# Will this change to a Trainium2 kernel pass its check?

The kernel runs 3 model parts in a row (whispd, granmoe, helium) on the 8 cores of one Trainium2 chip. It is written with Tile and Bass and kept as a source tree under src/, which a build step joins into one file. The check builds it, runs it in the instruction-level simulator with the race detector on, and compares the outputs with a reference. The source before the change passes.

## The change

~~~diff
--- a/src/granmoe/loads.py
+++ b/src/granmoe/loads.py
@@ -5,9 +5,8 @@
     rows = [(k.t.moe_gain_in[:, s : s + n], gain[f : f + 128 * n].rearrange("(p c) -> p c", c=n)) for s, f, n in BLOCKS]
     return rows + [(k.t.gates[:], k.ins["granmoe_gates"][:, :])]
 GATES = {
-    (0, "wg"): [("kv.in1", 8)],
-    (0, "wd"): [(f"heads2.{g}", 4) for g in range(4)],
-    (1, "wd"): [(f"y0.{r}", 2) for r in range(6)],
+    (1, "wg"): [*((f"heads2.{g}", 4) for g in range(4)), ("heads2.left", 16)],
+    (2, "wg"): [(f"y0.{r}", 2) for r in range(6)],
 }
 def weights(k):
     out = []
--- a/src/schedule.py
+++ b/src/schedule.py
@@ -8,72 +8,72 @@
 from src.helium import tokens as helium_tokens
 from src.whispd import cross_attn, cross_kv, cross_q, handover, loads, mlp, norms, out_proj, qkv, self_attn
 def emit(k):
-    every = loads.weights(k) + granmoe_loads.weights(k) + helium_loads.weights(k)
+    first, second = loads.weights(k)
+    every = first + second + granmoe_loads.weights(k) + helium_loads.weights(k)
     index = {load.name: i for i, load in enumerate(every)}
-    enter(k, every)
+    enter(k, every, len(first))
     whispd(k, index)
     granmoe(k, index)
     helium(k, index)
     settle(k)
-def enter(k, every):
+def enter(k, every, n):
     vectors.fetch(k, k.act, "gain", loads.group(k, "gain"))
     stream.issue(k, every[:1], 0)
+    vectors.fetch(k, k.sp, "kv", loads.group(k, "kv"))
+    stream.issue(k, every[1:n], 1)
     vectors.fetch(k, k.sp, "qkv", loads.group(k, "qkv"))
-    stream.issue(k, every[1:], 1)
+    stream.issue(k, every[n:], n)
     tables.logs(k)
     k.locate()
     consts.emit(k)
     exchange.meet(k)
-    for name in ("kv", "cross", "mlp"):
+    for name in ("cross", "mlp"):
         vectors.fetch(k, k.pool, name, loads.group(k, name))
     vectors.fetch(k, k.pool, "granmoe", granmoe_loads.vectors(k))
     vectors.fetch(k, k.pool, "helium", helium_loads.vectors(k))
+def source_tile(k, i, index):
+    cross_kv.keys(k, i, index)
+    cross_kv.values(k, i, index)
+    if i < cross_kv.OWN - 1:
+        cross_kv.turned(k, i + 1, index)
+        cross_kv.lifted(k, i + 1)
 def whispd(k, index):
     t = k.t
     k.pe.wait_ge(k.sem("consts.pool"), 1)
-    warm.spin(k, 46)
-    qkv.seed(k)
+    warm.spin(k, 36)
     norms.enter(k, index)
-    qkv.emit(k, index)
     cross_kv.turned(k, 0, index)
     cross_kv.lifted(k, 0)
+    source_tile(k, 0, index)
+    norms.turn_in(k)
+    cross_kv.copies(k, 0)
+    for i in (1, 2, 3):
+        source_tile(k, i, index)
+        cross_kv.copies(k, i)
+    cross_kv.piece(k, 0)
+    qkv.seed(k)
+    qkv.emit(k, index)
     self_attn.scores(k)
     self_attn.maxima(k)
-    cross_kv.keys(k, 0, index)
+    cross_kv.keys(k, 4, index)
     self_attn.shift(k)
-    cross_kv.values(k, 0, index)
+    cross_kv.values(k, 4, index)
     self_attn.mix(k)
-    cross_kv.turned(k, 1, index)
-    cross_kv.lifted(k, 1)
+    cross_kv.turned(k, 5, index)
     self_attn.turned(k)
     out_proj.gather(k, "heads", t.mix_t, t.mix_all, ("self.dve", 5))
-    cross_kv.copies(k, 0)
-    out_proj.seed_x(k, index)
-    for i in (1, 2):
-        cross_kv.keys(k, i, index)
-        cross_kv.values(k, i, index)
-        cross_kv.copies(k, i)
-        cross_kv.turned(k, i + 1, index)
-        cross_kv.lifted(k, i + 1)
-    cross_kv.turned(k, 4, index)
-    cross_kv.lifted(k, 4)
-    norms.other_gains(k)
-    cross_q.seed(k)
-    out_proj.project(k, "heads", index, "wo", t.mix_all)
-    for i in (3, 4):
-        cross_kv.keys(k, i, index)
-        cross_kv.values(k, i, index)
-    norms.before_cross(k)
-    cross_kv.copies(k, 3)
-    cross_kv.piece(k, 0)
-    cross_kv.turned(k, 5, index)
-    cross_q.emit(k, index)
     cross_kv.lifted(k, 5)
     cross_kv.copies(k, 4)
-    cross_kv.keys(k, 5, index)
-    cross_kv.values(k, 5, index)
-    cross_kv.copies(k, 5, by_act=True)
+    out_proj.seed_x(k, index)
+    source_tile(k, 5, index)
+    cross_kv.copies(k, 5)
     cross_kv.piece(k, 1)
+    cross_q.seed(k)
+    warm.spin(k, 16)
+    norms.other_gains(k)
+    out_proj.project(k, "heads", index, "wo", t.mix_all)
+    norms.before_cross(k)
+    cross_q.emit(k, index)
     out_proj.seed_bias(k)
     cross_attn.emit(k)
     cross_attn.finish(k)
--- a/src/whispd/cross_kv.py
+++ b/src/whispd/cross_kv.py
@@ -20,9 +20,7 @@
     t, ps, mem_t = k.t, k.ps[5 + i % 2], k.t.mem_t[:, i % 2]
     if i == 0:
         need(k, k.pe, index, "wck.0")
-        wait(k, k.pe, ("qkv.dve", 2), ("vec.kv", 48))
-    if i == 1:
-        wait(k, k.pe, ("self.dve", 4))
+        wait(k, k.pe, ("vec.kv", 32), ("consts.dve", 2))
     wait(k, k.pe, ("kv.out", max(3 * i - 3, 0)), ("kv.mem_t", i + 1))
     for n, (out, cols) in enumerate(pair_and_third(ps, 128)):
         row(k.pe, out, t.rows[0:1, B_CK + cols.start : B_CK + cols.stop], t.ones[0:1, 0:128], opens=n == 0)
--- a/src/whispd/cross_q.py
+++ b/src/whispd/cross_q.py
@@ -5,7 +5,7 @@
 from src.whispd.config import B_CQ, E
 from src.whispd.qkv import pair_and_third
 def seed(k):
-    wait(k, k.pe, ("vec.cross", 48))
+    wait(k, k.pe, ("vec.cross", 64))
     for i, (out, cols) in enumerate(pair_and_third(k.ps[4], 96)):
         row(k.pe, out, k.t.rows[0:1, B_CQ + cols.start : B_CQ + cols.stop], k.t.ones[0:1, 0:96], opens=i == 0)
 def emit(k, index):
--- a/src/whispd/loads.py
+++ b/src/whispd/loads.py
@@ -11,8 +11,8 @@
 GROUPS = {
     "gain": ("g_a", "b_a"),
     "qkv": ("b_q", "b_k", "b_v"),
-    "kv": ("b_ck", "b_cv", "b_o"),
-    "cross": ("g_c", "b_c", "b_cq"),
+    "kv": ("b_ck", "b_cv"),
+    "cross": ("b_o", "g_c", "b_c", "b_cq"),
     "mlp": ("b_co", "g_m", "b_m", "b_up", "b_down"),
 }
 def group(k, name):
@@ -24,19 +24,22 @@
     mem = k.ins["whispd_mem"].rearrange("(i p) d -> p i d", p=128)
     down = k.ins["whispd_w_down"].rearrange("(m p) n -> p m n", p=128)
     mem = [Load(f"mem.{i}", k.t.mem[:, 3 * i : 3 * i + 3, :], mem[:, 3 * i : 3 * i + 3, :]) for i in range(2)]
-    return [
+    first = [
         Load("x", k.t.x[:], k.ins["whispd_x"].rearrange("(p r) d -> r p d", p=2)),
-        *_rows(k, "wq", "w_q"),
-        *_rows(k, "wk", "w_k"),
-        *_rows(k, "wv", "w_v"),
         mem[0],
         *_rows(k, "wck", "w_ck"),
         *_rows(k, "wcv", "w_cv"),
         mem[1],
+    ]
+    heads = (*((f"heads.{g}", 4) for g in range(4)), ("heads.left", 16))
+    return first, [
+        *_rows(k, "wq", "w_q"),
+        *_rows(k, "wk", "w_k"),
+        *_rows(k, "wv", "w_v"),
         *_rows(k, "wo", "w_o", 2),
         *_rows(k, "wcq", "w_cq"),
-        *_rows(k, "wco", "w_co", 2),
-        *_rows(k, "wup", "w_up", 2, tuple((f"heads.{g}", 4) for g in range(4))),
+        *_rows(k, "wco", "w_co", 2, heads),
+        *_rows(k, "wup", "w_up", 2),
         *[Load(f"wdown.{i}", k.t.wdown[:, 3 * i : 3 * i + 3, :], down[:, 3 * i : 3 * i + 3, :]) for i in range(2)],
     ]
 
--- a/src/whispd/norms.py
+++ b/src/whispd/norms.py
@@ -15,10 +15,12 @@
     k.dve.tensor_copy(out=t.gains[:, 0:12], in_=t.gains_in[:, 0:12]).then_inc(k.sem("gains.dve"), 1)
     k.dve.wait_ge(k.sem("gains.dve"), 1)
     k.act.wait_ge(k.sem("gains.dve"), 1)
+def turn_in(k):
+    t = k.t
     ready = [[("ln_a.dve", 8 + 2 * i), ("consts.pool", 1)] for i in range(2)]
     prenorm.transposed(k, "ln_a", 2, _of(k, c.GAIN_A), _of(k, c.BIAS_A), 2, t.h_t, ready)
 def other_gains(k):
-    wait(k, k.dve, ("vec.cross", 48), ("vec.mlp", 80))
+    wait(k, k.dve, ("vec.cross", 64), ("vec.mlp", 80))
     k.dve.tensor_copy(out=k.t.gains[:, 12:36], in_=k.t.gains_in[:, 12:36]).then_inc(k.sem("gains.dve"), 1)
     k.dve.wait_ge(k.sem("gains.dve"), 2)
     k.act.wait_ge(k.sem("gains.dve"), 2)
--- a/src/whispd/out_proj.py
+++ b/src/whispd/out_proj.py
@@ -7,7 +7,7 @@
 HALVES = ((0, 0, 512), (1, 512, 768))
 def seed_x(k, index):
     need(k, k.pe, index, "x")
-    wait(k, k.pe, ("vec.kv", 48))
+    wait(k, k.pe, ("vec.cross", 64))
     x = k.t.x[:].rearrange("q p d -> q (p d)")
     for bank, lo, hi in HALVES:
         out = k.ps[bank][0:ROWS, 0 : hi - lo]
--- a/src/whispd/qkv.py
+++ b/src/whispd/qkv.py
@@ -1,33 +1,29 @@
 from src.common.kinds import ds
 from src.common.matmul import chain, row
 from src.common.order import wait
-from src.common.prenorm import ORDER, ready
 from src.common.stream import need
 from src.whispd.config import B_K, B_Q, B_V, E, ROWS
 def pair_and_third(bank, n):
     return ((bank[:, 0:n], slice(0, 2 * E)), (bank[0:E, n : 2 * n], slice(2 * E, 3 * E)))
 def seed(k):
     t, ps = k.t, k.ps
-    wait(k, k.pe, ("vec.qkv", 48), ("consts.dve", 2))
-    for bank, first in ((4, B_Q), (5, B_K)):
+    wait(k, k.pe, ("vec.qkv", 48), ("consts.dve", 2), ("ln_a.lo", 3), ("ln_a.hi", 3))
+    for bank, first in ((4, B_Q), (2, B_K)):
         for i, (out, cols) in enumerate(pair_and_third(ps[bank], 192)):
             row(k.pe, out, t.rows[0:1, first + cols.start : first + cols.stop], t.ones[0:1, 0:192], opens=i == 0)
     for j in range(2):
-        row(k.pe, ps[6][0:ROWS, j * 192 : j * 192 + 192], t.ones[0:1, 0:96], t.rows[0:1, B_V : B_V + 192], opens=j == 0)
+        row(k.pe, ps[3][0:ROWS, j * 192 : j * 192 + 192], t.ones[0:1, 0:96], t.rows[0:1, B_V : B_V + 192], opens=j == 0)
 def emit(k, index):
     t, ps, pe = k.t, k.ps, k.pe
     done = k.sem("qkv.pe")
-    for bank, name in ((4, "wq"), (5, "wk")):
+    for bank, name in ((4, "wq"), (2, "wk")):
         need(k, pe, index, name + ".0")
         for out, cols in pair_and_third(ps[bank], 192):
-            for c in ORDER:
-                if bank == 4 and cols.start == 0:
-                    ready(k, pe, "ln_a", c)
-                last = chain(pe, out, [(getattr(t, name)[:, c, cols], t.h_t[:, c, :])])
+            last = chain(pe, out, [(getattr(t, name)[:, c, cols], t.h_t[:, c, :]) for c in range(6)])
         last.then_inc(done, 1)
     need(k, pe, index, "wv.0")
     for j in range(2):
-        last = chain(pe, ps[6][0:ROWS, j * 192 : j * 192 + 192], [(t.h_t[:, c, j * 96 : j * 96 + 96], t.wv[:, c, :]) for c in range(6)])
+        last = chain(pe, ps[3][0:ROWS, j * 192 : j * 192 + 192], [(t.h_t[:, c, j * 96 : j * 96 + 96], t.wv[:, c, :]) for c in range(6)])
     last.then_inc(done, 1)
     copies(k)
 def copies(k):
@@ -38,8 +34,8 @@
     k.act.copy(out=t.queries[0:E, 0:3:2, :], in_=both[:, :, mine]).then_inc(act, 1)
     k.act.copy(out=t.queries[0:E, 1, :], in_=ps[4][E : 2 * E, mine]).then_inc(act, 1)
     k.dve.wait_ge(k.sem("qkv.pe"), 2)
-    k.dve.tensor_copy(out=t.keys[0:E, 0:3:2, :], in_=ps[5][0:E, 0:384].rearrange("e (h r) -> e h r", h=2)).then_inc(dve, 1)
-    k.dve.tensor_copy(out=t.keys[0:E, 1, :], in_=ps[5][E : 2 * E, 0:192]).then_inc(dve, 1)
+    k.dve.tensor_copy(out=t.keys[0:E, 0:3:2, :], in_=ps[2][0:E, 0:384].rearrange("e (h r) -> e h r", h=2)).then_inc(dve, 1)
+    k.dve.tensor_copy(out=t.keys[0:E, 1, :], in_=ps[2][E : 2 * E, 0:192]).then_inc(dve, 1)
     k.act.wait_ge(k.sem("qkv.pe"), 3)
-    k.act.copy(out=t.values[:, :, :, 0:E], in_=ps[6][0:ROWS, 0:384].rearrange("r (j h e) -> r j h e", j=2, h=3)).then_inc(act, 1)
+    k.act.copy(out=t.values[:, :, :, 0:E], in_=ps[3][0:ROWS, 0:384].rearrange("r (j h e) -> r j h e", j=2, h=3)).then_inc(act, 1)
 
--- a/src/whispd/self_attn.py
+++ b/src/whispd/self_attn.py
@@ -4,12 +4,12 @@
 from src.common.order import wait
 from src.common.transpose import turn
 from src.whispd.config import E, HEADS, ROWS, SCALE, WIDE
-SHIFTED = (4, 3)
+SHIFTED = (4, 2)
 def scores(k):
     t, ps, pe = k.t, k.ps, k.pe
     ident = t.ident[0:ROWS, 0:ROWS]
     wait(k, pe, ("consts.pool", 5), ("qkv.act", 2), ("qkv.dve", 2))
-    for bank, heads in ((2, (0, 1)), (3, (2,))):
+    for bank, heads in ((4, (0, 1)), (2, (2,))):
         n = len(heads)
         wide = t.mask[:, ds(k.at.pe_mask, 192)].rearrange("q (o r) -> q o r", o=1).broadcast_to([ROWS, n, 192])
         chain(pe, ps[bank][0:ROWS, 0 : n * 192].rearrange("q (h r) -> q h r", h=n), [(ident, wide)], opens=True)
@@ -20,15 +20,15 @@
     t, ps, pe = k.t, k.ps, k.pe
     done, dve = k.sem("self.pe"), k.sem("self.dve")
     k.dve.wait_ge(done, 1)
-    softmax.negated_max(k.dve, t.neg[:, 0:2], ps[2][0:ROWS, 0:384].rearrange("q (h r) -> q h r", h=2)).then_inc(dve, 1)
+    softmax.negated_max(k.dve, t.neg[:, 0:2], ps[4][0:ROWS, 0:384].rearrange("q (h r) -> q h r", h=2)).then_inc(dve, 1)
     k.dve.wait_ge(done, 2)
-    softmax.negated_max(k.dve, t.neg[:, 2:3], ps[3][0:ROWS, 0:192]).then_inc(dve, 1)
+    softmax.negated_max(k.dve, t.neg[:, 2:3], ps[2][0:ROWS, 0:192]).then_inc(dve, 1)
     wait(k, pe, ("qkv.act", 3), ("self.dve", 2))
     for h in range(HEADS):
-        last = softmax.max_row(pe, ps[6][E : E + 1, h * 96 : h * 96 + 96], t.neg[:, h : h + 1], t.ident)
+        last = softmax.max_row(pe, ps[3][E : E + 1, h * 96 : h * 96 + 96], t.neg[:, h : h + 1], t.ident)
     last.then_inc(done, 1)
     k.act.wait_ge(done, 3)
-    k.act.copy(out=t.queries[E : E + 1], in_=ps[6][E : E + 1, 0:288].rearrange("e (h q) -> e h q", h=3)).then_inc(k.sem("self.act"), 1)
+    k.act.copy(out=t.queries[E : E + 1], in_=ps[3][E : E + 1, 0:288].rearrange("e (h q) -> e h q", h=3)).then_inc(k.sem("self.act"), 1)
 def shift(k):
     t, ps, pe = k.t, k.ps, k.pe
     done = k.sem("self.pe")
@@ -50,15 +50,15 @@
     for j in range(2):
         wait(k, pe, ("self.act", 2 + j))
         for h in range(HEADS):
-            last = chain(pe, ps[6][0:ROWS, h * WIDE : h * WIDE + WIDE], [(t.probs[:, j, h * 96 : h * 96 + 96], t.values[:, j, h, :])], opens=j == 0 and h == 0)
+            last = chain(pe, ps[3][0:ROWS, h * WIDE : h * WIDE + WIDE], [(t.probs[:, j, h * 96 : h * 96 + 96], t.values[:, j, h, :])], opens=j == 0 and h == 0)
     last.then_inc(done, 1)
     k.dve.wait_ge(done, 6)
-    mixed = ps[6][0:ROWS, 0 : HEADS * WIDE].rearrange("q (h e) -> q h e", h=HEADS)
+    mixed = ps[3][0:ROWS, 0 : HEADS * WIDE].rearrange("q (h e) -> q h e", h=HEADS)
     softmax.divide(k.dve, t.mixed[:].rearrange("q (h e) -> q h e", h=HEADS), mixed, t.inverse[:], k.sem("self.dve"), 2)
 def turned(k):
     t, done = k.t, k.sem("self.pe")
     wait(k, k.pe, ("self.dve", 4))
-    turn(k.pe, [(k.pb[2][0:32, j * 96 : j * 96 + 96], t.mixed[:, j:192:6]) for j in range(6)], t.ident).then_inc(done, 1)
+    turn(k.pe, [(k.pb[4][0:32, j * 96 : j * 96 + 96], t.mixed[:, j:192:6]) for j in range(6)], t.ident).then_inc(done, 1)
     k.dve.wait_ge(done, 7)
-    k.dve.tensor_copy(out=t.mix_t[:], in_=k.pb[2][0:32, 0:576]).then_inc(k.sem("self.dve"), 1)
+    k.dve.tensor_copy(out=t.mix_t[:], in_=k.pb[4][0:32, 0:576]).then_inc(k.sem("self.dve"), 1)
 
~~~

## Review

The diff reorders cross_kv ahead of qkv and moves PSUM banks, the gates on weight loads and the vector groups. Which files does src/ hold, so that the two sides of each semaphore and bank can be found?

~~~text
$ wc -l src/*
    1 src/NAME
  206 src/build.py
   35 src/common/arena.py
   31 src/common/consts.py
   22 src/common/context.py
   53 src/common/exchange.py
   15 src/common/kinds.py
    9 src/common/matmul.py
    3 src/common/order.py
   14 src/common/plan.py
   58 src/common/prenorm.py
   20 src/common/routes.py
   14 src/common/softmax.py
   16 src/common/stream.py
    6 src/common/tables.py
    6 src/common/transpose.py
    7 src/common/vectors.py
    3 src/common/warm.py
   39 src/granmoe/combine.py
    9 src/granmoe/config.py
   59 src/granmoe/experts.py
   21 src/granmoe/loads.py
   34 src/granmoe/plan.py
   49 src/granmoe/tokens.py
   48 src/helium/attend.py
   34 src/helium/cache.py
   11 src/helium/config.py
   16 src/helium/fold.py
   22 src/helium/loads.py
   19 src/helium/output.py
   45 src/helium/plan.py
   31 src/helium/qkv.py
   23 src/helium/tokens.py
   24 src/main.py
  131 src/schedule.py
   13 src/whispd/config.py
   79 src/whispd/cross_attn.py
   50 src/whispd/cross_kv.py
   22 src/whispd/cross_q.py
   31 src/whispd/handover.py
   41 src/whispd/loads.py
   47 src/whispd/mlp.py
   28 src/whispd/norms.py
   31 src/whispd/out_proj.py
   60 src/whispd/plan.py
   44 src/whispd/qkv.py
   63 src/whispd/self_attn.py
 1643 total
~~~

The listing gave 1643 lines in all, over the three stage folders, src/common and the files directly under src/. In src/whispd/cross_kv.py, which PSUM banks, semaphores and counts do turned, lifted, keys, values, copies and piece use, and what does OWN equal?

~~~text
$ cat -n src/whispd/cross_kv.py | sed -n '1,50p'
1	from src.common import exchange
2	from src.common.matmul import chain, row
3	from src.common.order import wait
4	from src.common.stream import need
5	from src.common.transpose import turn
6	from src.whispd.config import B_CK, B_CV, E, HEADS
7	from src.whispd.qkv import pair_and_third
8	OWN = 6
9	PIECES = ((0, 4), (4, 6))
10	def turned(k, i, index):
11	    t = k.t
12	    need(k, k.pe, index, f"mem.{i // 3}")
13	    wait(k, k.pe, ("kv.mem_t", i))
14	    turn(k.pe, [(k.pb[7][:, c * 128 : c * 128 + 128], t.mem[:, i, c:768:6]) for c in range(6)], t.ident).then_inc(k.sem("kv.turned"), 1)
15	def lifted(k, i):
16	    t = k.t
17	    wait(k, k.act, ("kv.turned", i + 1), ("kv.pe", max(i - 1, 0)))
18	    k.act.copy(out=t.mem_t[:, i % 2], in_=k.pb[7][:, 0:768].rearrange("p (c r) -> p c r", c=6)).then_inc(k.sem("kv.mem_t"), 1)
19	def keys(k, i, index):
20	    t, ps, mem_t = k.t, k.ps[5 + i % 2], k.t.mem_t[:, i % 2]
21	    if i == 0:
22	        need(k, k.pe, index, "wck.0")
23	        wait(k, k.pe, ("qkv.dve", 2), ("vec.kv", 48))
24	    if i == 1:
25	        wait(k, k.pe, ("self.dve", 4))
26	    wait(k, k.pe, ("kv.out", max(3 * i - 3, 0)), ("kv.mem_t", i + 1))
27	    for n, (out, cols) in enumerate(pair_and_third(ps, 128)):
28	        row(k.pe, out, t.rows[0:1, B_CK + cols.start : B_CK + cols.stop], t.ones[0:1, 0:128], opens=n == 0)
29	        chain(k.pe, out, [(t.wck[:, c, cols], mem_t[:, c, :]) for c in range(6)])
30	def values(k, i, index):
31	    t, ps, mem_t = k.t, k.ps[5 + i % 2], k.t.mem_t[:, i % 2]
32	    if i == 0:
33	        need(k, k.pe, index, "wcv.0")
34	    row(k.pe, ps[:, 256:448], t.ones[0:1, 0:128], t.rows[0:1, B_CV : B_CV + 192])
35	    chain(k.pe, ps[:, 256:448], [(mem_t[:, c, :], t.wcv[:, c, :]) for c in range(6)]).then_inc(k.sem("kv.pe"), 1)
36	def copies(k, i, by_act=False):
37	    t, ps, out = k.t, k.ps[5 + i % 2], k.sem("kv.out")
38	    engine, copy = (k.act, k.act.copy) if by_act else (k.dve, k.dve.tensor_copy)
39	    wait(k, engine, ("kv.pe", i + 1), ("kv.out", 3 * i))
40	    copy(out=t.keys_c[0:E, i, 0:3:2, :], in_=ps[0:E, 0:256].rearrange("e (h r) -> e h r", h=2)).then_inc(out, 1)
41	    copy(out=t.keys_c[0:E, i, 1, :], in_=ps[E : 2 * E, 0:128]).then_inc(out, 1)
42	    copy(out=t.values_c[:, i, :, 0:E], in_=ps[:, 256:448].rearrange("r (h e) -> r h e", h=HEADS)).then_inc(out, 1)
43	def piece(k, n):
44	    t, (lo, hi) = k.t, PIECES[n]
45	    wait(k, k.pool, ("kv.out", 3 * hi))
46	    flat = lambda ap: ap.rearrange("p i h e -> p (i h e)")
47	    exchange.across_halves(k, f"kv.in{n}", [
48	        (flat(t.keys_c[0:E, OWN + lo : OWN + hi]), flat(t.keys_c[0:E, lo:hi])),
49	        (flat(t.values_c[:, OWN + lo : OWN + hi]), flat(t.values_c[:, lo:hi])),
50	    ])
~~~

cross_kv.py gave banks 5 and 6 by i modulo 2, bank 7 for the turned tiles, OWN equal to 6, and kv.out rising by 3 per copies. In src/schedule.py as it was, what order do the emissions and the entry fetches have?

~~~text
$ cat -n src/schedule.py | sed -n '1,80p'
1	from src.common import consts, exchange, stream, tables, vectors, warm
2	from src.granmoe import combine, experts
3	from src.granmoe import loads as granmoe_loads
4	from src.granmoe import tokens as granmoe_tokens
5	from src.helium import attend, cache, fold, output
6	from src.helium import loads as helium_loads
7	from src.helium import qkv as helium_qkv
8	from src.helium import tokens as helium_tokens
9	from src.whispd import cross_attn, cross_kv, cross_q, handover, loads, mlp, norms, out_proj, qkv, self_attn
10	def emit(k):
11	    every = loads.weights(k) + granmoe_loads.weights(k) + helium_loads.weights(k)
12	    index = {load.name: i for i, load in enumerate(every)}
13	    enter(k, every)
14	    whispd(k, index)
15	    granmoe(k, index)
16	    helium(k, index)
17	    settle(k)
18	def enter(k, every):
19	    vectors.fetch(k, k.act, "gain", loads.group(k, "gain"))
20	    stream.issue(k, every[:1], 0)
21	    vectors.fetch(k, k.sp, "qkv", loads.group(k, "qkv"))
22	    stream.issue(k, every[1:], 1)
23	    tables.logs(k)
24	    k.locate()
25	    consts.emit(k)
26	    exchange.meet(k)
27	    for name in ("kv", "cross", "mlp"):
28	        vectors.fetch(k, k.pool, name, loads.group(k, name))
29	    vectors.fetch(k, k.pool, "granmoe", granmoe_loads.vectors(k))
30	    vectors.fetch(k, k.pool, "helium", helium_loads.vectors(k))
31	def whispd(k, index):
32	    t = k.t
33	    k.pe.wait_ge(k.sem("consts.pool"), 1)
34	    warm.spin(k, 46)
35	    qkv.seed(k)
36	    norms.enter(k, index)
37	    qkv.emit(k, index)
38	    cross_kv.turned(k, 0, index)
39	    cross_kv.lifted(k, 0)
40	    self_attn.scores(k)
41	    self_attn.maxima(k)
42	    cross_kv.keys(k, 0, index)
43	    self_attn.shift(k)
44	    cross_kv.values(k, 0, index)
45	    self_attn.mix(k)
46	    cross_kv.turned(k, 1, index)
47	    cross_kv.lifted(k, 1)
48	    self_attn.turned(k)
49	    out_proj.gather(k, "heads", t.mix_t, t.mix_all, ("self.dve", 5))
50	    cross_kv.copies(k, 0)
51	    out_proj.seed_x(k, index)
52	    for i in (1, 2):
53	        cross_kv.keys(k, i, index)
54	        cross_kv.values(k, i, index)
55	        cross_kv.copies(k, i)
56	        cross_kv.turned(k, i + 1, index)
57	        cross_kv.lifted(k, i + 1)
58	    cross_kv.turned(k, 4, index)
59	    cross_kv.lifted(k, 4)
60	    norms.other_gains(k)
61	    cross_q.seed(k)
62	    out_proj.project(k, "heads", index, "wo", t.mix_all)
63	    for i in (3, 4):
64	        cross_kv.keys(k, i, index)
65	        cross_kv.values(k, i, index)
66	    norms.before_cross(k)
67	    cross_kv.copies(k, 3)
68	    cross_kv.piece(k, 0)
69	    cross_kv.turned(k, 5, index)
70	    cross_q.emit(k, index)
71	    cross_kv.lifted(k, 5)
72	    cross_kv.copies(k, 4)
73	    cross_kv.keys(k, 5, index)
74	    cross_kv.values(k, 5, index)
75	    cross_kv.copies(k, 5, by_act=True)
76	    cross_kv.piece(k, 1)
77	    out_proj.seed_bias(k)
78	    cross_attn.emit(k)
79	    cross_attn.finish(k)
80	    out_proj.gather(k, "heads2", t.mix_t2, t.mix_all2, ("cross.mix_t", 1))
~~~

Besides the schedule, the diff splits norms.enter and adds norms.turn_in. The call of prenorm.transposed now stands in turn_in, and the new seed waits on ln_a.lo and ln_a.hi at 3. In src/common/prenorm.py, which engine raises ln_a.lo and ln_a.hi, how often, and which banks does transposed write and read?

~~~text
$ cat -n src/common/prenorm.py | sed -n '1,58p'
1	from src.common.kinds import ADD, FN, MUL, SUB
2	from src.common.order import wait
3	from src.common.transpose import turn
4	EPS = 1e-5
5	def statistics(k, name, tiles):
6	    t, d = k.t, k.sem(name + ".dve")
7	    for i, tile in enumerate(tiles):
8	        for j, (src, _, waits) in enumerate(tile):
9	            wait(k, k.dve, *waits)
10	            k.dve.bn_stats(out=t.ln_stats[:, i, j, :], in_=src).then_inc(d, 1)
11	        k.dve.wait_ge(d, 3 * i + 2)
12	        k.dve.bn_aggr(out=t.ln_mean[:, i, :], in_=t.ln_stats[:, i].rearrange("p a b -> p (a b)")).then_inc(d, 1)
13	        rstd(k, name, i)
14	def rstd(k, name, i):
15	    t, a = k.t, k.sem(name + ".act")
16	    wait(k, k.act, (name + ".dve", 3 * i + 3))
17	    k.act.activation(out=t.ln_rstd[:, i : i + 1], in_=t.ln_mean[:, i, 1:2], func=FN.Ln, bias=EPS).then_inc(a, 1)
18	    k.act.wait_ge(a, 2 * i + 1)
19	    k.act.activation(out=t.ln_rstd[:, i : i + 1], in_=t.ln_rstd[:, i : i + 1], func=FN.Exp, scale=-0.5).then_inc(a, 1)
20	def normalize(k, name, tiles):
21	    t, d = k.t, k.sem(name + ".dve")
22	    for i, tile in enumerate(tiles):
23	        k.dve.wait_ge(k.sem(name + ".act"), 2 * i + 2)
24	        for src, first, _ in tile:
25	            xn = t.xn[:, i, first : first + src.shape[-1]]
26	            k.dve.tensor_scalar(out=xn, in0=src, scalar1=t.ln_mean[:, i, 0:1], scalar2=t.ln_rstd[:, i : i + 1], op0=SUB, op1=MUL).then_inc(d, 1)
27	def normalize_banks(k, name, tile):
28	    t, d = k.t, k.sem(name + ".dve")
29	    (one, _, _), (two, first, _) = tile
30	    k.dve.wait_ge(k.sem(name + ".act"), 2)
31	    k.dve.scalar_tensor_tensor(out=t.ln_shift[:], in0=t.ln_mean[:, 0, 0:1], scalar=-1.0, in1=t.ln_rstd[:, 0:1], op0=MUL, op1=MUL).then_inc(d, 1)
32	    k.dve.tensor_scalar(out=t.xn[:, 0, 0:first], in0=one, scalar1=t.ln_mean[:, 0, 0:1], scalar2=t.ln_rstd[:, 0:1], op0=SUB, op1=MUL).then_inc(d, 1)
33	    wait(k, k.act, (name + ".dve", 4))
34	    k.act.activation(out=t.xn[:, 0, first:768], in_=two, func=FN.Identity, scale=t.ln_rstd[:, 0:1], bias=t.ln_shift[:, 0:1]).then_inc(k.sem(name + ".act"), 1)
35	def transposed(k, name, m, gain, bias, bank, out, ready_at):
36	    t, rows = k.t, 96 * m
37	    for i in range(m):
38	        wait(k, k.pe, *ready_at[i])
39	        for part in (0, 1):
40	            dst = k.pb[bank + part]
41	            last = turn(k.pe, [(dst[:, c * rows + i * 96 : c * rows + i * 96 + 96], t.xn[:, i, 3 * part + c : 768 : 6]) for c in range(3)], t.ident)
42	            if i == m - 1:
43	                last.then_inc(k.sem(name + ".pe"), 1)
44	    k.dve.wait_ge(k.sem(name + ".pe"), 1)
45	    for c in range(3):
46	        src = k.pb[bank][:, c * rows : (c + 1) * rows]
47	        k.dve.tensor_scalar(out=out[:, c, :], in0=src, scalar1=gain[:, c : c + 1], scalar2=bias[:, c : c + 1], op0=MUL, op1=ADD).then_inc(k.sem(name + ".lo"), 1)
48	    k.act.wait_ge(k.sem(name + ".pe"), 2)
49	    for c in range(3, 6):
50	        src = k.pb[bank + 1][:, (c - 3) * rows : (c - 2) * rows]
51	        k.act.activation(out=out[:, c, :], in_=src, func=FN.Identity, scale=gain[:, c : c + 1], bias=bias[:, c : c + 1]).then_inc(k.sem(name + ".hi"), 1)
52	def residual(k, name, tile, gain, bias, bank, out):
53	    statistics(k, name, [tile])
54	    normalize_banks(k, name, tile)
55	    transposed(k, name, 1, gain, bias, bank, out, [[(name + ".dve", 5), (name + ".act", 3)]])
56	ORDER = (0, 3, 1, 4, 2, 5)
57	def ready(k, engine, name, c):
58	    engine.wait_ge(k.sem(name + (".lo" if c < 3 else ".hi")), c % 3 + 1)
~~~

Those lines showed rises of ln_a.lo by the vector engine and ln_a.hi by the activation engine, three each, after reading banks 2 and 3. In src/whispd/self_attn.py, which writes of banks 4, 2 and 3 now overlap earlier readers, and under which waits?

~~~text
$ cat -n src/whispd/self_attn.py | sed -n '1,63p'
1	from src.common import softmax
2	from src.common.kinds import ds
3	from src.common.matmul import chain
4	from src.common.order import wait
5	from src.common.transpose import turn
6	from src.whispd.config import E, HEADS, ROWS, SCALE, WIDE
7	SHIFTED = (4, 3)
8	def scores(k):
9	    t, ps, pe = k.t, k.ps, k.pe
10	    ident = t.ident[0:ROWS, 0:ROWS]
11	    wait(k, pe, ("consts.pool", 5), ("qkv.act", 2), ("qkv.dve", 2))
12	    for bank, heads in ((2, (0, 1)), (3, (2,))):
13	        n = len(heads)
14	        wide = t.mask[:, ds(k.at.pe_mask, 192)].rearrange("q (o r) -> q o r", o=1).broadcast_to([ROWS, n, 192])
15	        chain(pe, ps[bank][0:ROWS, 0 : n * 192].rearrange("q (h r) -> q h r", h=n), [(ident, wide)], opens=True)
16	        for i, h in enumerate(heads):
17	            last = chain(pe, ps[bank][0:ROWS, i * 192 : i * 192 + 192], [(t.queries[0:E, h, :], t.keys[0:E, h, :])])
18	        last.then_inc(k.sem("self.pe"), 1)
19	def maxima(k):
20	    t, ps, pe = k.t, k.ps, k.pe
21	    done, dve = k.sem("self.pe"), k.sem("self.dve")
22	    k.dve.wait_ge(done, 1)
23	    softmax.negated_max(k.dve, t.neg[:, 0:2], ps[2][0:ROWS, 0:384].rearrange("q (h r) -> q h r", h=2)).then_inc(dve, 1)
24	    k.dve.wait_ge(done, 2)
25	    softmax.negated_max(k.dve, t.neg[:, 2:3], ps[3][0:ROWS, 0:192]).then_inc(dve, 1)
26	    wait(k, pe, ("qkv.act", 3), ("self.dve", 2))
27	    for h in range(HEADS):
28	        last = softmax.max_row(pe, ps[6][E : E + 1, h * 96 : h * 96 + 96], t.neg[:, h : h + 1], t.ident)
29	    last.then_inc(done, 1)
30	    k.act.wait_ge(done, 3)
31	    k.act.copy(out=t.queries[E : E + 1], in_=ps[6][E : E + 1, 0:288].rearrange("e (h q) -> e h q", h=3)).then_inc(k.sem("self.act"), 1)
32	def shift(k):
33	    t, ps, pe = k.t, k.ps, k.pe
34	    done = k.sem("self.pe")
35	    strip = t.mask_t[:].rearrange("r j q -> r (j q)")
36	    for j, bank in enumerate(SHIFTED):
37	        hidden = strip[:, ds(k.at.pe_mask + 96 * j, 96)].rearrange("r (o q) -> r o q", o=1).broadcast_to([ROWS, HEADS, 96])
38	        chain(pe, ps[bank][0:ROWS, 0:288].rearrange("r (h q) -> r h q", h=3), [(t.ident[0:ROWS, 0:ROWS], hidden)], opens=True)
39	    wait(k, pe, ("self.act", 1))
40	    for j, bank in enumerate(SHIFTED):
41	        for h in range(HEADS):
42	            last = chain(pe, ps[bank][0:ROWS, h * 96 : h * 96 + 96], [(t.keys[:, h, j * 96 : j * 96 + 96], t.queries[:, h, :])])
43	        last.then_inc(done, 1)
44	        k.act.wait_ge(done, 4 + j)
45	        softmax.weights(k.act, t.probs[:, j, :], ps[bank][0:ROWS, 0:288], SCALE).then_inc(k.sem("self.act"), 1)
46	def mix(k):
47	    t, ps, pe = k.t, k.ps, k.pe
48	    done = k.sem("self.pe")
49	    wait(k, pe, ("consts.dve", 3))
50	    for j in range(2):
51	        wait(k, pe, ("self.act", 2 + j))
52	        for h in range(HEADS):
53	            last = chain(pe, ps[6][0:ROWS, h * WIDE : h * WIDE + WIDE], [(t.probs[:, j, h * 96 : h * 96 + 96], t.values[:, j, h, :])], opens=j == 0 and h == 0)
54	    last.then_inc(done, 1)
55	    k.dve.wait_ge(done, 6)
56	    mixed = ps[6][0:ROWS, 0 : HEADS * WIDE].rearrange("q (h e) -> q h e", h=HEADS)
57	    softmax.divide(k.dve, t.mixed[:].rearrange("q (h e) -> q h e", h=HEADS), mixed, t.inverse[:], k.sem("self.dve"), 2)
58	def turned(k):
59	    t, done = k.t, k.sem("self.pe")
60	    wait(k, k.pe, ("self.dve", 4))
61	    turn(k.pe, [(k.pb[2][0:32, j * 96 : j * 96 + 96], t.mixed[:, j:192:6]) for j in range(6)], t.ident).then_inc(done, 1)
62	    k.dve.wait_ge(done, 7)
63	    k.dve.tensor_copy(out=t.mix_t[:], in_=k.pb[2][0:32, 0:576]).then_inc(k.sem("self.dve"), 1)
~~~

The hazards are banks 2, 3 and 4 reused, banks 5, 6 and 7 used ahead of qkv, the vec counts, and gate cycles on the load queue. Another suspicion is that in the changed turned the vector engine reads pb[4], and cross_q.seed writes ps[4] next. Which lines of src/common define the warm, order, turn, vectors and matmul helpers, wait, start something or name a bank?

~~~text
$ grep -rnE 'def (spin|wait|turn|fetch|chain|row)|matmul|transpose|wait_ge|dma_start|start=|bank' src/common
src/common/transpose.py:1:def turn(pe, blocks, ident):
src/common/transpose.py:5:        last = pe.transpose(out, src, ident[0:rows, 0:rows])
src/common/warm.py:1:def spin(k, count, bank=7):
src/common/warm.py:3:        k.pe.matmul(k.ps[bank][:, 0:128], lhsT=k.t.ident[:], rhs=k.t.ident[:], start=True, stop=True, skip_group_check=True)
src/common/arena.py:26:def banks(psum):
src/common/arena.py:34:        nc.psum_tensor("banks", [128, 8 * 512], F32),
src/common/stream.py:10:            k.sp.wait_ge(k.sem(name), count)
src/common/stream.py:12:            k.sp.wait_ge(slot(k, i), 16 * (i // RING))
src/common/stream.py:13:        k.sp.dma_start(out=load.dst, in_=load.src).then_inc(slot(k, i), 16)
src/common/stream.py:16:    engine.wait_ge(slot(k, i), 16 * (i // RING + 1))
src/common/order.py:1:def wait(k, engine, *conditions):
src/common/order.py:3:        engine.wait_ge(k.sem(name), count)
src/common/vectors.py:1:def fetch(k, engine, group, rows):
src/common/vectors.py:3:        engine.dma_start(out=out, in_=src).then_inc(k.sem(f"vec.{group}"), 16)
src/common/matmul.py:1:def chain(pe, out, pairs, opens=False):
src/common/matmul.py:4:        last = pe.matmul(out, lhsT=lhs_t, rhs=rhs, start=opens and i == 0, stop=i == len(pairs) - 1, skip_group_check=True)
src/common/matmul.py:6:def row(pe, out, ones, bias, opens=False):
src/common/exchange.py:32:    engine.wait_ge(k.sem(name), count)
src/common/exchange.py:35:        engine.wait_ge(k.sem(f"{name}.{sender}"), count)
src/common/exchange.py:38:        engine.wait_ge(k.sem(name + ".left"), count)
src/common/exchange.py:51:            k.pool.wait_ge(k.sem("blank"), i)
src/common/exchange.py:53:            k.pool.wait_ge(k.sem("blank"), i + 1)
src/common/context.py:9:        self.ps, self.pb = arena.banks(psum)
src/common/softmax.py:6:    return pe.matmul(out, lhsT=negated, rhs=ident[0:rows, 0:rows], start=True, stop=True, skip_group_check=True)
src/common/softmax.py:12:    dve.wait_ge(sem, at + 1)
src/common/prenorm.py:3:from src.common.transpose import turn
src/common/prenorm.py:11:        k.dve.wait_ge(d, 3 * i + 2)
src/common/prenorm.py:18:    k.act.wait_ge(a, 2 * i + 1)
src/common/prenorm.py:23:        k.dve.wait_ge(k.sem(name + ".act"), 2 * i + 2)
src/common/prenorm.py:27:def normalize_banks(k, name, tile):
src/common/prenorm.py:30:    k.dve.wait_ge(k.sem(name + ".act"), 2)
src/common/prenorm.py:35:def transposed(k, name, m, gain, bias, bank, out, ready_at):
src/common/prenorm.py:40:            dst = k.pb[bank + part]
src/common/prenorm.py:44:    k.dve.wait_ge(k.sem(name + ".pe"), 1)
src/common/prenorm.py:46:        src = k.pb[bank][:, c * rows : (c + 1) * rows]
src/common/prenorm.py:48:    k.act.wait_ge(k.sem(name + ".pe"), 2)
src/common/prenorm.py:50:        src = k.pb[bank + 1][:, (c - 3) * rows : (c - 2) * rows]
src/common/prenorm.py:52:def residual(k, name, tile, gain, bias, bank, out):
src/common/prenorm.py:54:    normalize_banks(k, name, tile)
src/common/prenorm.py:55:    transposed(k, name, 1, gain, bias, bank, out, [[(name + ".dve", 5), (name + ".act", 3)]])
(41 lines in all)
~~~

In src/whispd/cross_q.py, which bytes of ps[4] does seed write, does it open the bank, and which waits precede?

~~~text
$ cat -n src/whispd/cross_q.py | sed -n '1,22p'
1	from src.common.matmul import chain, row
2	from src.common.order import wait
3	from src.common.prenorm import ORDER, ready
4	from src.common.stream import need
5	from src.whispd.config import B_CQ, E
6	from src.whispd.qkv import pair_and_third
7	def seed(k):
8	    wait(k, k.pe, ("vec.cross", 48))
9	    for i, (out, cols) in enumerate(pair_and_third(k.ps[4], 96)):
10	        row(k.pe, out, k.t.rows[0:1, B_CQ + cols.start : B_CQ + cols.stop], k.t.ones[0:1, 0:96], opens=i == 0)
11	def emit(k, index):
12	    t, ps = k.t, k.ps[4]
13	    need(k, k.pe, index, "wcq.0")
14	    for out, cols in pair_and_third(ps, 96):
15	        for c in ORDER:
16	            if cols.start == 0:
17	                ready(k, k.pe, "ln_c", c)
18	            last = chain(k.pe, out, [(t.wcq[:, c, cols], t.h_t[:, c, 0:96])])
19	    last.then_inc(k.sem("cq.pe"), 1)
20	    k.act.wait_ge(k.sem("cq.pe"), 1)
21	    k.act.copy(out=t.queries_c[0:E, 0:3:2, :], in_=ps[0:E, 0:192].rearrange("e (h q) -> e h q", h=2)).then_inc(k.sem("cq.act"), 1)
22	    k.act.copy(out=t.queries_c[0:E, 1, :], in_=ps[E : 2 * E, 0:96]).then_inc(k.sem("cq.act"), 1)
~~~

cross_q.seed waits for vec.cross alone and writes ps[4]. Open is how the simulator judges an unordered pair.

~~~text
$ grep -rnE '[Rr]ace' docs
(library or docs, not printed)
~~~

The docs lines did not show how a race is judged. In src/common/softmax.py, which raises self.dve, what count does divide reach, so that 5 is the copy's own increment?

~~~text
$ cat -n src/common/softmax.py | sed -n '1,14p'
1	from src.common.kinds import FN, FREE, MAX, MUL
2	def negated_max(dve, out, scores):
3	    return dve.tensor_reduce(out=out, in_=scores, axis=FREE, op=MAX, negate=True)
4	def max_row(pe, out, negated, ident):
5	    rows = negated.shape[0]
6	    return pe.matmul(out, lhsT=negated, rhs=ident[0:rows, 0:rows], start=True, stop=True, skip_group_check=True)
7	def weights(act, out, shifted, scale):
8	    return act.activation(out=out, in_=shifted, func=FN.Exp, scale=scale)
9	def divide(dve, out, mixed, inverse, sem, at):
10	    rows, heads, wide = mixed.shape
11	    dve.reciprocal(out=inverse, in_=mixed[:, :, wide - 1]).then_inc(sem, 1)
12	    dve.wait_ge(sem, at + 1)
13	    by_head = inverse.rearrange("p (h o) -> p h o", o=1).broadcast_to([rows, heads, wide - 1])
14	    return dve.tensor_tensor(out=out, in0=mixed[:, :, 0 : wide - 1], in1=by_head, op=MUL).then_inc(sem, 1)
~~~

softmax.py showed that divide raises self.dve to 3 and 4, so the copy from bank 4 gives 5. Among the waits of the tensor engine in src/whispd, in each spelling used, does one name self.dve at 5?

~~~text
$ grep -rnE 'wait\(k, (k\.)?pe,|(k\.)?pe\.wait_ge|need\(k, (k\.)?pe|landed(_by_each)?\(k, (k\.)?pe|ready\(k, (k\.)?pe|"self\.dve"' src/whispd
src/whispd/cross_attn.py:15:        wait(k, k.pe, ("cq.act", 2), ("kv.out", 12))
src/whispd/cross_attn.py:17:        wait(k, k.pe, ("kv.out", 18))
src/whispd/cross_attn.py:18:        exchange.landed(k, k.pe, f"kv.in{j - 1}", 8)
src/whispd/cross_attn.py:20:        wait(k, k.pe, ("cross.max", n - RING + 1))
src/whispd/cross_attn.py:29:    wait(k, k.pe, ("cross.max", 8 + 2 * h))
src/whispd/cross_attn.py:37:    wait(k, k.pe, ("cross.exp", u - 1) if u >= 2 else ("kv.mem_t", 6))
src/whispd/cross_attn.py:38:    wait(k, k.pe, ("cross.row", h + 1))
src/whispd/cross_attn.py:49:            wait(k, k.pe, ("cross.exp", ROUNDS * h + i // 4 + 1))
src/whispd/cross_attn.py:76:    wait(k, k.pe, ("cross.div", 2))
src/whispd/cross_q.py:8:    wait(k, k.pe, ("vec.cross", 48))
src/whispd/cross_q.py:13:    need(k, k.pe, index, "wcq.0")
src/whispd/cross_q.py:17:                ready(k, k.pe, "ln_c", c)
src/whispd/cross_kv.py:12:    need(k, k.pe, index, f"mem.{i // 3}")
src/whispd/cross_kv.py:13:    wait(k, k.pe, ("kv.mem_t", i))
src/whispd/cross_kv.py:22:        need(k, k.pe, index, "wck.0")
src/whispd/cross_kv.py:23:        wait(k, k.pe, ("qkv.dve", 2), ("vec.kv", 48))
src/whispd/cross_kv.py:25:        wait(k, k.pe, ("self.dve", 4))
src/whispd/cross_kv.py:26:    wait(k, k.pe, ("kv.out", max(3 * i - 3, 0)), ("kv.mem_t", i + 1))
src/whispd/cross_kv.py:33:        need(k, k.pe, index, "wcv.0")
src/whispd/handover.py:21:    exchange.landed_by_each(k, k.pe, "slices", 4, 4)
src/whispd/handover.py:22:    wait(k, k.pe, ("consts.dve", 7))
src/whispd/mlp.py:20:        need(k, k.pe, index, f"wup.{i}")
src/whispd/mlp.py:24:                ready(k, k.pe, "ln_m", c)
src/whispd/mlp.py:39:        need(k, k.pe, index, f"wdown.{i}")
src/whispd/mlp.py:42:            wait(k, k.pe, ("mlp.act", m // 3 + 1))
src/whispd/self_attn.py:11:    wait(k, pe, ("consts.pool", 5), ("qkv.act", 2), ("qkv.dve", 2))
src/whispd/self_attn.py:21:    done, dve = k.sem("self.pe"), k.sem("self.dve")
src/whispd/self_attn.py:26:    wait(k, pe, ("qkv.act", 3), ("self.dve", 2))
src/whispd/self_attn.py:39:    wait(k, pe, ("self.act", 1))
src/whispd/self_attn.py:49:    wait(k, pe, ("consts.dve", 3))
src/whispd/self_attn.py:51:        wait(k, pe, ("self.act", 2 + j))
src/whispd/self_attn.py:57:    softmax.divide(k.dve, t.mixed[:].rearrange("q (h e) -> q h e", h=HEADS), mixed, t.inverse[:], k.sem("self.dve"), 2)
src/whispd/self_attn.py:60:    wait(k, k.pe, ("self.dve", 4))
src/whispd/self_attn.py:63:    k.dve.tensor_copy(out=t.mix_t[:], in_=k.pb[2][0:32, 0:576]).then_inc(k.sem("self.dve"), 1)
src/whispd/out_proj.py:9:    need(k, k.pe, index, "x")
src/whispd/out_proj.py:10:    wait(k, k.pe, ("vec.kv", 48))
src/whispd/out_proj.py:17:    wait(k, k.pe, ("vec.mlp", 80), ("ln_c.dve", 5), ("ln_c.act", 3))
src/whispd/out_proj.py:26:        need(k, k.pe, index, f"{weights}.{i}")
src/whispd/out_proj.py:27:    exchange.landed_by_each(k, k.pe, name, 4, 4)
src/whispd/qkv.py:11:    wait(k, k.pe, ("vec.qkv", 48), ("consts.dve", 2))
(43 lines in all)
~~~

No tensor-engine wait printed for src/whispd asks for self.dve at 5. The kernel's own order for instructions is still open, because Tile could add waits between engines or a section could switch that off. How does src/main.py open Tile: is the body a critical section?

~~~text
$ grep -rnE . src/main.py
1:from src import schedule
2:from src.common import arena
3:from src.common import plan as shared
4:from src.common.context import Context
5:from src.granmoe import config as granmoe
6:from src.granmoe import plan as granmoe_plan
7:from src.helium import config as helium
8:from src.helium import plan as helium_plan
9:from src.whispd import config as whispd
10:from src.whispd import plan as whispd_plan
11:def input_shard_spec():
12:    return {**whispd.SPEC, **granmoe.SPEC, **helium.SPEC}
13:def tile_stack_whispd_granmoe_helium_kernel(tc, ins, outs):
14:    nc = tc.nc
15:    slab, banks = arena.slab(nc)
16:    with slab, banks as psum:
17:        k = Context(tc, ins, psum, shared.PLACES + whispd_plan.PLACES + granmoe_plan.PLACES + helium_plan.PLACES)
18:        with tc.tile_critical(name="stack"):
19:            schedule.emit(k)
20:        y0, y1, y2 = outs
21:        nc.sync.dma_start(out=y0[0:128, :], in_=k.t.y0[:])
22:        nc.sync.dma_start(out=y0[128:192, :], in_=k.t.y0_rest[:])
23:        nc.sync.dma_start(out=y1[:, :], in_=k.t.y1[:])
24:        nc.sync.dma_start(out=y2[:, :], in_=k.t.y2[:].rearrange("b r c -> b (r c)"))
~~~

main.py puts schedule.emit in one tile_critical; the four output DMAs follow outside it. What do docs say of instructions inside tile_critical: are dependences between its engines the author's own task?

~~~text
$ grep -rnE 'tile_critical.*(sync|semaphore|wait|depend|order)' docs/trainium-docs/programming-models
(library or docs, not printed)
~~~

02-tile.md line 118 says that Tile puts no waits of its own between the instructions of a tile_critical body. The remaining question: does the check report the unordered pair on bank 4?

## Verdict

1. The change puts cross_kv tiles 0 to 3 before qkv, leaves Q in bank 4, moves K from 5 to 2 and V from 6 to 3, puts self-attention on banks 4, 2 and 3, and regroups vectors and gates.
2. Deadlock: kv.out 12 for piece 0 comes from copies 0 to 3, which need nothing of heads; wo precedes the gated wco. Tile 0 to 5 counts of kv.mem_t, kv.pe and kv.out close in emission order.
3. Banks 2 and 3: seed waits ln_a.lo and ln_a.hi 3; scores wait qkv.act 2 and qkv.dve 2; max_row waits qkv.act 3; shift follows self.dve 2; mix waits self.act 2. This hazard is closed.
4. Bank 7: the 16 warm.spin matmuls follow keys 5, which waits kv.mem_t 6. This hazard is closed too. The vec groups of 2 and 4 give counts of 32 and 64.
5. Bank 4: self_attn.turned now transposes into pb[4][0:32, 0:576], and the vector engine copies it to mix_t, raising self.dve to 5. Before, this was bank 2.
6. Now cross_q.seed writes ps[4][:, 0:96] and [0:E, 96:192] next, waiting only vec.cross 64. Ahead of it the tensor engine has self.dve 4, kv.out 12 (copies 3, before mix_t) and kv.mem_t 6 (activation engine, from kv.turned 6 and kv.pe 4). None reaches self.dve 5; Tile puts no waits of its own between the instructions of a tile_critical body.
7. This weighs most and likely fires.

Forecast: data race.

## The check

~~~text
tile_stack_whispd_granmoe_helium.py: 45 modules, 1481 lines
E   concourse.bass_interp.WorkerRaceCondition: Worker process crashed during simulation: 1 (exit code 1), 2 (exit code 1), 3 (exit code 1), 4 (exit code 1), 5 (exit code 1), 6 (exit code 1), 7 (exit code 1), 8 (exit code 1)
E   Worker 1 raised bass_rust.PsumBankConflict: PSUM bank conflict (core 0): PE WRITE(banks) and the earlier DVE READ(banks) both use PSUM bank 4, partitions 0-31, and nothing orders them: the earlier instruction is DVE instruction #43 and engine PE is only synchronized with DVE instructions through #42. Two engines may not access one 2048-byte PSUM bank within the same 32-partition quadrant at the same time, reads included and whether or not their bytes overlap (here partitions 0-31 on DVE and 0-127 on PE): the bank is one single-ported RAM per partition and the hardware does not arbitrate. On trn2 the NEFF runs to completion and NRT reports TRAINIUM_NC_ERROR_TYPE_PSUM_COLLISION (NRT_EXEC_COMPLETED_WITH_ERR, code 1004), a colliding read can return corrupted data and a colliding Activation or DVE write is mostly dropped; measured for every pairing of a PE write, an Activation read or write and a DVE read or write in one block, clean across quadrants and across banks. Order the two with a semaphore wait, or put them on different banks. (neuron-cc's scheduler fences such pairs, in a pa
E   Prior Instruction I-1824 : DVE TensorCopy wait:S[self.pe]>=7 out=[dt.bfloat16@timed_kernel/mix_t_133_set:[[576, 32], [1, 576]]] in=[dt.bfloat16@banks_set+4096:[[8192, 32], [1, 576]]]  update:S[self.dve]++1 layer=timed_kernel
E   Current Instruction I-3922 :  PE Matmult wait:S[vec.cross]>=64 out=[dt.float32@banks_set+2048:[[4096, 128], [1, 96]]] in=[dt.bfloat16@timed_kernel/ones_95_set:[[192, 1], [1, 96]], dt.bfloat16@timed_kernel/rows_115_set+576:[[4224, 1], [1, 128]]] start_tensor_calc=True stop_tensor_calc=True tile_size=(32, 128) tile_position=(0, 0)  layer=timed_kernel
E   Prior READ AP: PhysicalAccessPattern(ap=[[8192, 32], [1, 576]], offset=4096, dtype=dt.bfloat16, dynamic_ap_info=None, memref='banks', memsetref='banks_set', shape_register=None, bass_ap=None)
E   Current WRITE AP: PhysicalAccessPattern(ap=[[4096, 128], [1, 96]], offset=2048, dtype=dt.float32, dynamic_ap_info=None, memref='banks', memsetref='banks_set', shape_register=None, bass_ap=None)
E   Prior Instruction Traceback:
E     File "test_sim_stack_whispd_granmoe_helium.py", line 1161, in test_tile_stack_whispd_granmoe_helium
E       _rtest()
E     File "test_sim_stack_whispd_granmoe_helium.py", line 867, in test_tile_stack_whispd_granmoe_helium
E       _ret = tile_stack_whispd_granmoe_helium_kernel(tc, ins, outs)
E     File "src/main.py:19, in tile_stack_whispd_granmoe_helium_kernel
E       schedule__emit(k)
E     File "src/schedule.py:15, in schedule__emit
E       schedule__whispd(k, index)
E     File "src/schedule.py:63, in schedule__whispd
E       whispd_self_attn__turned(k)
E     File "src/whispd/self_attn.py:63, in whispd_self_attn__turned
E       k.dve.tensor_copy(out=t.mix_t[:], in_=k.pb[4][0:32, 0:576]).then_inc(k.sem("self.dve"), 1)
E   Current Instruction Traceback:
E     File "test_sim_stack_whispd_granmoe_helium.py", line 1161, in test_tile_stack_whispd_granmoe_helium
E       _rtest()
E     File "test_sim_stack_whispd_granmoe_helium.py", line 867, in test_tile_stack_whispd_granmoe_helium
E       _ret = tile_stack_whispd_granmoe_helium_kernel(tc, ins, outs)
E     File "src/main.py:19, in tile_stack_whispd_granmoe_helium_kernel
E       schedule__emit(k)
E     File "src/schedule.py:15, in schedule__emit
E       schedule__whispd(k, index)
E     File "src/schedule.py:71, in schedule__whispd
E       whispd_cross_q__seed(k)
E     File "src/whispd/cross_q.py:10, in whispd_cross_q__seed
E       common_matmul__row(k.pe, out, k.t.rows[0:1, whispd_config__B_CQ + cols.start : whispd_config__B_CQ + cols.stop], k.t.ones[0:1, 0:96], opens=i == 0)
E     File "src/common/matmul.py:7, in common_matmul__row
E       return common_matmul__chain(pe, out, [(ones, bias)], opens)
E     File "src/common/matmul.py:4, in common_matmul__chain
E       last = pe.matmul(out, lhsT=lhs_t, rhs=rhs, start=opens and i == 0, stop=i == len(pairs) - 1, skip_group_check=True)
E   (The other workers' errors are in this exception's `raised`, and on stderr.)
1 failed
~~~

## Finding the cause

The result confirms that the seed's write of bank 4 is unordered with the DVE copy in self_attn.turned, as the review found. This patch adds the missing counter to the seed's wait. The question is whether another unordered pair or a blocked wait shows once that one is gone.

The message names a PSUM bank conflict: the tensor engine's matmul from src/whispd/cross_q.py line 10 writes bank 4, and the vector engine's tensor_copy at src/whispd/self_attn.py line 63 reads pb[4]. The change moved that transpose and copy from pb[2] to pb[4], the bank that cross_q.seed opens. The copy raises self.dve from 4 to 5, but the seed waits for vec.cross 64 alone. The last tensor-engine wait on self.dve ahead of it is for 4, in self_attn.turned. Keys 5 waits for kv.out 12, reached by copies 3 before the mix_t copy, so it gives no later order. Through self.dve 4 the tensor engine knows the divide, one vector instruction before the copy, which fits the message's instructions 42 and 43.

~~~diff
--- a/src/whispd/cross_q.py
+++ b/src/whispd/cross_q.py
@@ -5,7 +5,7 @@
 from src.whispd.config import B_CQ, E
 from src.whispd.qkv import pair_and_third
 def seed(k):
-    wait(k, k.pe, ("vec.cross", 64))
+    wait(k, k.pe, ("vec.cross", 64), ("self.dve", 5))
     for i, (out, cols) in enumerate(pair_and_third(k.ps[4], 96)):
         row(k.pe, out, k.t.rows[0:1, B_CQ + cols.start : B_CQ + cols.stop], k.t.ones[0:1, 0:96], opens=i == 0)
 def emit(k, index):
~~~

The check likely passes. The copy needs self.pe 7, which the tensor engine raises in self_attn.turned ahead of the seed, so the new wait closes no cycle. Other bank reuses named in the review had ordering waits on the lines read.

~~~text
tile_stack_whispd_granmoe_helium.py: 45 modules, 1481 lines
Relative error of output 0 in the simulator: 4.667e-03
Relative error of output 1 in the simulator: 5.052e-03
Relative error of output 2 in the simulator: 5.985e-03
1 passed
~~~

## Why

The change moved the transpose in self_attn.turned, and the vector engine's tensor_copy of it into mix_t, from bank 2 to bank 4. That copy raises self.dve to 5. cross_q.seed then opens ps[4] on the tensor engine, waiting for vec.cross 64; the latest tensor-engine wait on self.dve before it was for 4, and kv.out 12 comes from copies emitted before the mix_t copy. The check raised PsumBankConflict on bank 4 between this copy and the seed's matmul. Adding self.dve 5 to the seed's wait was the sole edit, and the check then passed.

Before the change and in the passing version, the tensor engine had waited for the count of bank 4's latest reader (self.act 2, then self.dve 5) when cross_q.seed opened the bank; in the failing version that count was self.dve 5 and its waits on self.dve stopped at 4.

Read before the verdict: src/whispd/cross_kv.py:1-50, src/schedule.py:1-80, src/common/prenorm.py:1-58, src/whispd/self_attn.py:1-63, src/whispd/cross_q.py:1-22, src/common/softmax.py:1-14.
